# Will this change to a Trainium2 kernel pass its check?

The kernel runs 3 model parts in a row (beit, qwen317, starcoder3) on the 8 cores of one Trainium2 chip. It is written with Tile and Bass and kept as a source tree under src/, which a build step joins into one file. The check builds it, runs it in the instruction-level simulator with the race detector on, and compares the outputs with a reference. The source before the change passes.

## The change

~~~diff
--- a/src/schedule.py
+++ b/src/schedule.py
@@ -25,8 +25,8 @@
             at = beit_front(k)
             at, turned = beit_handover(k, at)
             at, *before = qwen_attention(k, at, turned)
-            at, y1_done = qwen_mlp(k, at, *before)
-            star_mlp(k, at, y1_done)
+            at, y0 = qwen_mlp(k, at, *before)
+            star_mlp(k, at, y0)
             finish(k)
         with tc.If(nc.sync.partition_id() == 0):
             for i in range(2):
@@ -168,76 +168,82 @@
 def qwen_mlp(k, at, attention_done, beit_down):
     nc, s, t = k.nc, k.s, k.t
     stream.issue(k, qwen.loads(k, 4, (s.got[13], 16)))
-    stream.issue(k, star.loads(k, 0, (attention_done, (s.got[14], 16))))
-    stream.issue(k, star.loads(k, 1, ()))
-    ups = []
-    for m in range(2):
-        w = at.w
-        for i in range(2):
-            for h in range(2):
-                q_mlp.block(k, w + i, w, m, i, h, 13 + m)
-                if m == i == h == 0:
-                    norm.table(k)
-                    at = q_tok.enter_finish(k, at, 1, 14)
-                    nc.gpsimd.wait_ge(s.got[14], 16)
-                    b_mlp.send(k, 12, (0, 1, 2), [beit_down])
-        at = at._replace(w=w + 2)
-        ups.append(w + 1)
-    stream.issue(k, star.loads(k, 2, ((s.pw, 2 * at.w),)))
-    stream.issue(k, star.loads(k, 3, ((s.got[18], 16),)))
-    nc.gpsimd.wait_ge(s.sent[12], 16)
-    for m in range(2):
-        at = q_mlp.down(k, at, m, ups[m], 10 + m)
-        q_attn.send(k, 15 + m, m, (at.w - 2, at.w - 1))
+    stream.issue(k, star.loads(k, 0, (attention_done,)))
+    stream.issue(k, star.loads(k, 1, ((s.got[15], 16),)))
+    w = at.w
+    for i in range(2):
+        for h in range(2):
+            q_mlp.block(k, w + i, w, 0, i, h, 13)
+            if i == h == 0:
+                norm.table(k)
+                at = q_tok.enter_finish(k, at, 1, 14)
+                nc.gpsimd.wait_ge(s.got[14], 16)
+                b_mlp.send(k, 12, (0, 1, 2), [beit_down])
+    at = q_mlp.down(k, at._replace(w=w + 2), 0, w + 1, 10)
+    q_attn.send(k, 15, 0, (at.w - 2, at.w - 1))
+    at = b_mlp.leave(k, at, (12,), (0, 1, 2))
+    by_done, w = (s.nd, at.dve), at.w
+    for h in range(2):
+        q_mlp.block(k, w, w, 1, 0, h, 14)
+    at = rows(k, at, t.by[:], t.brows[:], by_done, (by_act, by_act))
+    y0 = (at.n - 2, at.n - 1)
+    stream.issue(k, star.loads(k, 2, ((s.pw, 2 * w + 2),)))
+    q_mlp.block(k, w + 1, w, 1, 1, 0, 14)
+    norm.table(k)
+    n = at.n
+    at = s_tok.arrive_sum(k, q_tok.leave(k, at, 0, 15), 0, n)
+    step = [at]
+    def center():
+        step[0] = s_tok.arrive_center(k, step[0], 0)
+    q_mlp.block(k, w + 1, w, 1, 1, 1, 14, center)
+    at = s_tok.arrive_finish(k, step[0]._replace(w=w + 2), 0, 17)
+    stream.issue(k, star.loads(k, 3, ((s.pw, 2 * at.w), (s.got[17], 16))))
+    at = q_mlp.down(k, at, 1, w + 1, 11)
+    q_attn.send(k, 16, 1, (at.w - 2, at.w - 1))
     nc.gpsimd.wait_ge(s.pw, 2 * at.w)
     exchange.grant(k, 1)
-    norm.table(k)
-    at = b_mlp.leave(k, at, (12,), (0, 1, 2))
-    at = rows(k, at, t.by[:], t.brows[:], (s.nd, at.dve), (by_act, by_act))
-    y0 = (at.n - 2, at.n - 1)
-    for m in range(2):
-        warm(k, at.n, 3)
-        n = at.n
-        at = s_tok.arrive_sum(k, q_tok.leave(k, at, m, 15 + m), m, n)
-        warm(k, at.n, 3)
-        at = s_tok.arrive_center(k, at, m)
-        warm(k, at.n, 3)
-        at = s_tok.arrive_finish(k, at, m, 17 + m)
-    nc.gpsimd.wait_ge(s.got[18], 16)
-    publish(k, 19, k.y[0], t.brows[:], y0)
-    return at, (s.fn[n % 4], n // 4 + 1)
+    return at, y0
 def publish(k, x, y, out, ends):
     for n in ends:
         k.nc.gpsimd.wait_ge(k.s.fn[n % 4], n // 4 + 1)
     exchange.gather_rows(k, x, y[:, :].rearrange("(m r p) f -> m r p f", p=16, r=8), out)
-def star_mlp(k, at, y1_done):
+def star_mlp(k, at, y0):
     nc, s, t = k.nc, k.s, k.t
     w = at.w
-    for m in range(2):
-        for h in range(2):
-            s_mlp.block(k, w + m, m, h, 17 + m)
-        if m == 0:
-            at = rows(k, at, t.qy[:], t.qrows[:32, :2048], y1_done, (by_act, by_dve))
-            y1 = range(at.n - 4, at.n)
-            for n in y1[:2]:
-                nc.scalar.wait_ge(s.fn[n % 4], n // 4 + 1)
-            nc.scalar.copy(t.qrows[:32, 2048:], t.qrows[:32, :1024]).then_inc(s.res2, 1)
-    at = at._replace(w=w + 2)
+    for h in range(2):
+        s_mlp.block(k, w, 0, h, 17)
+    turned = at.n
+    at = s_mlp.turn(k, at._replace(w=w + 1), 0, w)
+    norm.table(k)
+    n = at.n
+    at = s_tok.arrive_sum(k, q_tok.leave(k, at, 1, 16), 1, n)
+    y1_done = (s.fn[n % 4], n // 4 + 1)
     for eng in (nc.scalar, nc.vector):
         for x in (15, 16):
             eng.wait_ge(s.sent[x], 16)
     nc.gpsimd.wait_ge(s.credit[1], 16)
+    at = s_tok.arrive_center(k, at, 1)
+    at = s_mlp.down(k, at, 0, 0, turned, 21)
+    nc.gpsimd.wait_ge(s.sent[12], 16)
+    at = s_tok.arrive_finish(k, at, 1, 18)
+    for i in (1, 2):
+        at = s_mlp.down(k, at, 0, i, turned, 21 + i)
+    publish(k, 19, k.y[0], t.brows[:], y0)
+    at = rows(k, at, t.qy[:], t.qrows[:32, :2048], y1_done, (by_act, by_dve))
+    for n in (at.n - 4, at.n - 3):
+        nc.scalar.wait_ge(s.fn[n % 4], n // 4 + 1)
+    nc.scalar.copy(t.qrows[:32, 2048:], t.qrows[:32, :1024]).then_inc(s.res2, 1)
+    publish(k, 20, k.y[1], t.qrows[:32, :2048], range(at.n - 4, at.n))
+    w = at.w
+    for h in range(2):
+        s_mlp.block(k, w, 1, h, 18)
     landed(k, nc.tensor, "sbias")
     nc.tensor.wait_ge(s.res2, 1)
-    for m in range(2):
-        n = at.n
-        at = s_mlp.turn(k, at, m, w + m)
-        for i in range(3):
-            at = s_mlp.down(k, at, m, i, n, 21 + 3 * m + i)
-            if m == 1:
-                at = s_tok.leave(k, at, 0, i, 21 + i, 27 + i)
-        if m == 0:
-            publish(k, 20, k.y[1], t.qrows[:32, :2048], y1)
+    turned = at.n
+    at = s_mlp.turn(k, at._replace(w=w + 1), 1, w)
+    for i in range(3):
+        at = s_mlp.down(k, at, 1, i, turned, 24 + i)
+        at = s_tok.leave(k, at, 0, i, 21 + i, 27 + i)
     for i in range(3):
         at = s_tok.leave(k, at, 1, i, 24 + i, 30 + i)
 
--- a/src/starcoder3/plan.py
+++ b/src/starcoder3/plan.py
@@ -8,7 +8,7 @@
     *stack(6_144, 0, 9, ("pick", [33, 32], BF)),
     *stack(Q, 4, 7, ("sup0_w", [128, 16, 768], BF)),
     *stack(arena.BEIT_W + 12_288, 5, 7, ("sup1_w", [128, 8, 768], BF)),
-    *stack(Q + 36_864, 6, 7, ("sdown_w", [128, 6, 3072], BF)),
+    *stack(Q + 24_576, 6, 7, ("sdown_w", [128, 6, 3072], BF)),
     *stack(A + 10_240, 5, 6, ("shall0", [128, 128, 24], BF)),
     *stack(A + 24_576, 5, 7, ("shall1", [128, 128, 24], BF)),
     *stack(A + 37_376, 5, 7, ("sx", [128, 32, 24], F32), ("shs", [128, 32, 24], BF)),
~~~

## Review

The change reorders qwen_mlp and star_mlp and moves sdown_w from Q + 36_864 to Q + 24_576. What do the lines of src/starcoder3/plan.py say about stages, tiles and their offsets around sdown_w?

~~~text
$ cat -n src/starcoder3/plan.py | sed -n '1,80p'
1	from src.common import arena
2	from src.common.arena import stack
3	from src.common.stream import by_features, by_rows
4	from src.common.types import BF, F32
5	A, Q = arena.ACTS, arena.QWEN_W
6	ROWS = [
7	    *stack(14_848, 0, 9, ("srow", [1, 768], BF)),
8	    *stack(6_144, 0, 9, ("pick", [33, 32], BF)),
9	    *stack(Q, 4, 7, ("sup0_w", [128, 16, 768], BF)),
10	    *stack(arena.BEIT_W + 12_288, 5, 7, ("sup1_w", [128, 8, 768], BF)),
11	    *stack(Q + 36_864, 6, 7, ("sdown_w", [128, 6, 3072], BF)),
12	    *stack(A + 10_240, 5, 6, ("shall0", [128, 128, 24], BF)),
13	    *stack(A + 24_576, 5, 7, ("shall1", [128, 128, 24], BF)),
14	    *stack(A + 37_376, 5, 7, ("sx", [128, 32, 24], F32), ("shs", [128, 32, 24], BF)),
15	    *stack(Q + 86_016, 6, 7, ("shr", [128, 2, 768], BF)),
16	    *stack(A, 7, 7, ("spart", [128, 2, 3072], BF), ("shidt", [128, 2, 768], BF)),
17	    *stack(A + 42_752, 7, 7, ("srows", [16, 6, 1024], BF)),
18	    *stack(Q + 73_728, 7, 7, ("sgot", [128, 2, 3072], BF)),
19	    *stack(arena.BEIT_W, 7, 7, *((f"sout{i}", [128, 1024], BF) for i in range(6))),
20	]
21	UNDER_OUT = ("qact", "qhr", "qhidt", "bqkv_w", "bo_w", "bup_w", "bdown_w", "sup1_w")
22	def loads(k, part, gates):
23	    up, t = k.ins["starcoder3_w_up"], k.t
24	    for gate in gates:
25	        k.nc.sync.wait_ge(*gate)
26	    if part == 0:
27	        yield "sup0", [d for h in range(2) for d in by_features(t.sup0_w[:, 8 * h:8 * h + 8, :], up, h)], None
28	    elif part == 1:
29	        yield "sup1", by_features(t.sup1_w, up, 2), None
30	        yield "sbias", [(t.qrows[32:33, :], k.ins["starcoder3_b_down"][:].unsqueeze(0))], None
31	    else:
32	        a, b = ((0, 4), (4, 6))[part - 2]
33	        yield f"sdown{part - 2}", by_rows(t.sdown_w[:, a:b], k.ins["starcoder3_w_down"][128 * a:128 * b, :], 1024), None
34	def up_weight(k, j, cols):
35	    return k.t.sup0_w[:, j, cols] if j < 16 else k.t.sup1_w[:, j - 16, cols]
~~~

plan.py line 11 puts sdown_w at Q + 36_864 for stages 6 to 7, and 6 x 3072 x 2 = 36_864 bytes, so the change makes it Q + 24_576 to Q + 61_440, right after sup0_w at line 9 (16 x 768 x 2 = 24_576). Line 11 alone does not show how stages and gates protect a tile. What do the lines of src/schedule.py from 1 on set out for imports, helpers and the order of the phases before qwen_mlp?

~~~text
$ cat -n src/schedule.py | sed -n '1,80p'
1	from types import SimpleNamespace
2	from src.beit import attention as b_attn, mlp as b_mlp, plan as beit, qkv as b_qkv, residual as b_res
3	from src.common import arena, consts, exchange, norm, sems, stream, vectors
4	from src.common.evac import by_act, by_dve
5	from src.common.gains import merge, scale
6	from src.common.rows import rows
7	from src.common.stream import landed
8	from src.common.types import At, BF, F32
9	from src.common.warm import warm
10	from src.qwen317 import attention as q_attn, mlp as q_mlp, plan as qwen, qkv as q_qkv, tables, tokens as q_tok
11	from src.starcoder3 import mlp as s_mlp, plan as star, tokens as s_tok
12	def run(tc, ins, outs):
13	    nc = tc.nc
14	    base = -(-nc.sbuf_base // 32) * 32
15	    with nc.sbuf_tensor("arena", [128, arena.SBUF // 2], BF), nc.psum_tensor("psum", [128, 4096], F32) as psum:
16	        t = arena.place(nc, base, consts.ROWS + beit.ROWS + qwen.ROWS + star.ROWS)
17	        k = SimpleNamespace(tc=tc, nc=nc, ins=ins, outs=outs, s=sems.take(tc), t=t, psum=psum, load={}, dmas=0)
18	        k.y = [nc.dram_tensor(f"y{i}", list(outs[i].shape), BF) for i in range(2)]
19	        done = {(k.s.end, 4): [v[:] for n, v in vars(t).items() if n[:4] != "sout" and n not in star.UNDER_OUT] + [psum[:, :]]}
20	        done |= {(k.s.got[21], 16): [getattr(t, n)[:] for n in star.UNDER_OUT]}
21	        done |= {(k.s.got[19 + i], 16): [k.y[i][:, :]] for i in range(2)}
22	        done |= {(k.s.got[27 + i], 16): [getattr(t, f"sout{i}")[:]] for i in range(6)}
23	        with tc.tile_critical(name="layers", done=done):
24	            begin(k)
25	            at = beit_front(k)
26	            at, turned = beit_handover(k, at)
27	            at, *before = qwen_attention(k, at, turned)
28	            at, y1_done = qwen_mlp(k, at, *before)
29	            star_mlp(k, at, y1_done)
30	            finish(k)
31	        with tc.If(nc.sync.partition_id() == 0):
32	            for i in range(2):
33	                nc.sync.dma_start(outs[i][:, :], k.y[i][:, :])
34	            for m in range(2):
35	                for i in range(3):
36	                    nc.sync.dma_start(outs[2][128 * m:128 * m + 128, 1024 * i:1024 * i + 1024], getattr(t, f"sout{3 * m + i}")[:])
37	def finish(k):
38	    nc, s = k.nc, k.s
39	    for x in range(33):
40	        if x not in (7, 9):
41	            nc.gpsimd.wait_ge(s.sent[x], 16)
42	    for c in range(2):
43	        nc.gpsimd.wait_ge(s.credit_sent[c], 16)
44	    for eng in (nc.tensor, nc.scalar, nc.vector, nc.gpsimd):
45	        eng.drain().then_inc(s.end, 1)
46	def begin(k):
47	    nc, s, t = k.nc, k.s, k.t
48	    stream.issue(k, beit.loads(k, 0))
49	    vectors.load(k, nc.scalar, s.vec, t.bvec, [f"beit_{n}" for n in beit.VECTORS[:2]])
50	    for i, n in enumerate("qkv"):
51	        nc.scalar.dma_start(t.bbias[:, i * 128:i * 128 + 128], k.ins[f"beit_b_{n}"][:].unsqueeze(0)).then_inc(s.vec, 16)
52	    norm.table(k)
53	    consts.build(k)
54	    nc.tensor.wait_ge(s.cp, 2)
55	    nc.tensor.wait_ge(s.cd, 6)
56	    warm(k, 0, 20)
57	    vectors.load(k, nc.gpsimd, s.vec2, t.bvec[:, 16:], [f"beit_{n}" for n in beit.VECTORS[2:]])
58	    nc.gpsimd.dma_start(t.brow[:], k.ins["beit_b_up"][:].unsqueeze(0)).then_inc(s.vec2, 16)
59	    vectors.load(k, nc.gpsimd, s.vec2, t.qvec, qwen.VECTORS)
60	    qwen.small(k, nc.gpsimd)
61	    nc.gpsimd.dma_start(t.srow[:], k.ins["starcoder3_b_up"][:].unsqueeze(0)).then_inc(s.vec2, 16)
62	    k.pid = nc.sync.partition_id()
63	    stream.issue(k, beit.loads(k, 1))
64	    stream.issue(k, qwen.loads(k, 0))
65	    stream.issue(k, beit.mlp_loads(k))
66	    stream.issue(k, qwen.loads(k, 1, (s.got[3], 16)))
67	    stream.issue(k, qwen.loads(k, 2, (s.got[8], 16)))
68	    stream.issue(k, qwen.loads(k, 3))
69	def beit_front(k):
70	    nc, s, t = k.nc, k.s, k.t
71	    at, turned = b_qkv.run(k, At())
72	    b_qkv.vectors(k)
73	    tables.vectors(k)
74	    at = b_res.start(k, at)
75	    nc.gpsimd.wait_ge(s.pn, at.n)
76	    exchange.grant(k, 0)
77	    nc.gpsimd.wait_ge(s.credit[0], 16)
78	    b_attn.ready(k, turned)
79	    return b_attn.run(k, at, (3, 4, 0, 1, 2), {3: (0, (3,)), 4: (1, (4,)), 2: (2, (0, 1, 2))}, {})
80	def beit_handover(k, at):
~~~

src/schedule.py line 10 names src/qwen317 as the package. Lines 12 to 36 show one tile_critical block with manual semaphores, and arena.place at line 16. Which Qwen tiles lie between Q + 24_576 and Q + 61_440, and in which stages, according to src/qwen317/plan.py?

~~~text
$ cat -n src/qwen317/plan.py | sed -n '1,80p'
1	from src.common import arena
2	from src.common.arena import stack
3	from src.common.stream import by_features, by_rows
4	from src.common.types import BF, F32
5	VECTORS = ("qwen317_g_a", "qwen317_g_m", "starcoder3_g_m", "starcoder3_b_m")
6	STARTS = (0, 16, 32, 56, 80)
7	A = arena.ACTS
8	ROWS = [
9	    *stack(4_096, 0, 9, ("qvec", [128, 80], BF), ("qvecf", [128, 80], F32), ("qms", [128, 2, 3], F32), ("qy", [128, 32, 16], BF)),
10	    *stack(arena.QWEN_W, 0, 3, ("qqkv_w", [128, 16, 512], BF), ("qo_w", [128, 2, 2048], BF)),
11	    *stack(arena.QWEN_W + 24_576, 0, 5, ("qgu_w", [128, 2, 16, 768], BF)),
12	    *stack(arena.QWEN_W + 73_728, 4, 5, ("qdown_w", [128, 6, 2048], BF)),
13	    *stack(arena.QWEN_W + 73_728, 2, 3, ("qn", [128, 2, 3, 128], F32), ("qsw", [128, 2, 3, 128], F32), ("qrot", [128, 2, 384], BF),
14	           ("qjunk", [128, 2, 3, 128], BF), ("qv", [128, 2, 3, 128], F32), ("qkt", [128, 3, 256], BF), ("qval", [128, 2, 128], BF),
15	           ("qp", [128, 4, 256], BF), ("qpts", [128, 2, 512], BF), ("qmix", [128, 2, 256], BF)),
16	    *stack(A + 62_720, 0, 3, ("qcg", [128, 2, 3, 128], F32), ("qsg", [128, 2, 3, 128], F32), ("qcs", [128, 2, 2, 64], BF), ("qg", [128, 2, 128], BF)),
17	    *stack(A + 62_720, 5, 9, ("qrows", [33, 3072], BF)),
18	    *stack(6_400, 2, 3, ("qz", [128, 256, 8], BF)),
19	    *stack(A + 42_752, 4, 5, ("qhall", [128, 256, 16], BF)),
20	    *stack(A + 50_944, 2, 5, ("qhs", [128, 32, 16], BF), ("qzs", [128, 32, 8], BF)),
21	    *stack(A + 52_480, 2, 6, ("qx", [128, 32, 16], F32)),
22	    *stack(A + 16_384, 3, 6, ("qgot", [128, 2, 2048], BF)),
23	    *stack(A + 30_720, 3, 6, ("qpart0", [128, 2048], BF)),
24	    *stack(A + 6_144, 3, 6, ("qpart1", [128, 2048], BF)),
25	    *stack(arena.BEIT_W, 5, 5, ("qact", [128, 2, 768], F32), ("qhr", [128, 2, 768], BF), ("qhidt", [128, 2, 768], BF)),
26	]
27	def loads(k, part, gate=None):
28	    ins, t = k.ins, k.t
29	    half = lambda i, n, h: by_features(t.qgu_w[:, i, 8 * h:8 * h + 8, :], ins[f"qwen317_w_{n}"], h)
30	    if part == 0:
31	        for n, a, b in (("q", 0, 256), ("k", 256, 384), ("v", 384, 512)):
32	            w = ins[f"qwen317_w_{n}"].rearrange("(h p j) n -> h p j n", p=128, j=8)
33	            yield f"qw{n}", [(t.qqkv_w[:, 8 * h:8 * h + 8, a:b], w[h]) for h in range(2)], gate
34	    elif part == 1:
35	        yield "qo_w", by_rows(t.qo_w, ins["qwen317_w_o"], 1024), gate
36	        yield "qwgate", half(0, "gate", 0) + half(0, "gate", 1), gate
37	    elif part < 4:
38	        yield f"qwup{part - 2}", half(1, "up", part - 2), gate
39	    else:
40	        yield "qdown", by_rows(t.qdown_w, ins["qwen317_w_down"], 1024), gate
41	def small(k, eng):
42	    ins, t, sem = k.ins, k.t, k.s.vec2
43	    for i, n in enumerate(("cos", "sin")):
44	        eng.dma_start(t.qcs[:, i], ins[f"qwen317_{n}"].rearrange("(m t) d -> t m d", t=128)).then_inc(sem, 16)
45	    for i, n in enumerate(("g_qn", "g_kn")):
46	        eng.dma_start(t.qg[:, i], ins[f"qwen317_{n}"][:].unsqueeze(0).to_broadcast([128, 128])).then_inc(sem, 16)
47	def vec(k, name):
48	    i = VECTORS.index(name)
49	    return k.t.qvecf[:, STARTS[i]:STARTS[i + 1]]
50	def part(k, m):
51	    return (k.t.qpart0, k.t.qpart1)[m]
~~~

qgu_w (line 11) spans Q + 24_576 to Q + 73_728, gate half first, so new sdown0 covers the whole gate part and sdown1 the first up half. Open: sdown loads against q_mlp.block, shidt and spart over shall0 and qpart1, the moved sent[12] wait. Which engines and PSUM banks do block and down in src/qwen317/mlp.py use?

~~~text
$ cat -n src/qwen317/mlp.py | sed -n '1,80p'
1	from src.common.arena import narrow16, wide
2	from src.common.evac import by_act, by_dve
3	from src.common.matmul import accumulate, accumulate_begin, flip
4	from src.common.stream import landed
5	from src.common.types import AF, OP
6	from src.qwen317.plan import part
7	def block(k, w, w_gate, m, i, h, x, between=None):
8	    nc, s, t = k.nc, k.s, k.t
9	    bank, cols = wide(k, w)[:, 512 * h:512 * h + 384], slice(384 * h, 384 * h + 384)
10	    if h == 0:
11	        nc.tensor.wait_ge(s.got[x], 16)
12	        landed(k, nc.tensor, *(("qwgate",), ("qwup0", "qwup1"))[i])
13	        nc.tensor.wait_ge(s.fw[w % 2], 2 * (w // 2))
14	    left, right = lambda j: t.qhall[:, m * 128:m * 128 + 128, j], lambda j: t.qgu_w[:, i, j, cols]
15	    if between is not None:
16	        accumulate_begin(k, bank, left, right, 8)
17	        between()
18	    accumulate(k, bank, left, right, 16, first=8 * (between is not None)).then_inc(s.pw, 1)
19	    if i == 0:
20	        nc.scalar.wait_ge(s.pw, 2 * w + 1 + h)
21	        nc.scalar.activation(t.qact[:, m, cols], bank, AF.Silu).then_inc(s.fw[w % 2], 1)
22	    else:
23	        nc.vector.wait_ge(s.fw[w_gate % 2], 2 * (w_gate // 2) + 2)
24	        nc.vector.wait_ge(s.pw, 2 * w + 1 + h)
25	        nc.vector.tensor_tensor(t.qhr[:, m, cols], t.qact[:, m, cols], bank, op=OP.mult).then_inc(s.fw[w % 2], 1)
26	def down(k, at, m, made, sent):
27	    nc, s, t, n = k.nc, k.s, k.t, at.n
28	    nc.tensor.wait_ge(s.fw[made % 2], 2 * (made // 2) + 2)
29	    flip(k, n, t.qhr[:, m, :], 6)
30	    by_dve(k, t.qhidt[:, m, :], narrow16(k, n)[:, :768], (s.pn, n + 1), s.fn[n % 4])
31	    landed(k, nc.tensor, "qdown")
32	    nc.tensor.wait_ge(s.fn[n % 4], n // 4 + 1)
33	    nc.scalar.wait_ge(s.sent[sent], 16)
34	    nc.vector.wait_ge(s.sent[sent], 16)
35	    for i in range(2):
36	        w = at.w + i
37	        nc.tensor.wait_ge(s.fw[w % 2], 2 * (w // 2))
38	        for h in range(2):
39	            cols, half = slice(1024 * i + 512 * h, 1024 * i + 512 * h + 512), slice(512 * h, 512 * h + 512)
40	            accumulate(k, wide(k, w)[:, half], lambda c: t.qhidt[:, m, c * 128:c * 128 + 128], lambda c: t.qdown_w[:, c, cols], 6).then_inc(s.pw, 1)
41	            (by_act if h else by_dve)(k, part(k, m)[:, cols], wide(k, w)[:, half], (s.pw, 2 * w + 1 + h), s.fw[w % 2])
42	    return at._replace(n=n + 1, w=at.w + 2)
~~~

Line 9 gives block a wide bank half per h; line 18 counts s.pw once per block, so pw 2w + 2 follows both gate halves of slot w. Which BEiT tiles share bytes with sup1_w, spart, shidt, srows and shall0, and until which stage?

~~~text
$ cat -n src/beit/plan.py | sed -n '1,75p'
1	from concourse import bass
2	from src.common import arena
3	from src.common.arena import stack
4	from src.common.stream import by_features, by_rows
5	from src.common.types import BF, F32
6	VECTORS = ("g_a", "b_a", "b_o", "ls_a", "g_m", "b_m", "b_down", "ls_m")
7	ROWS = [
8	    *stack(1_920, 0, 9, ("bvec", [128, 64], BF), ("bvecf", [128, 64], F32), ("lsbo", [128, 8], F32), ("lsbd", [128, 8], F32),
9	           ("mx", [128, 4], F32), ("rs", [128, 4], F32), ("nsum", [128, 48], F32), ("nrstd", [128, 48], F32),
10	           ("bst", [128, 2, 2, 6], F32), ("bmv", [128, 5, 2], F32), ("brs", [128, 5], F32), ("brow", [1, 512], BF)),
11	    *stack(arena.BEIT_W, 0, 1, ("bqkv_w", [128, 3, 8, 128], BF), ("bo_w", [128, 1024], BF)),
12	    *stack(arena.BEIT_W + 8_192, 0, 4, ("bup_w", [128, 8, 512], BF), ("bdown_w", [128, 4, 1024], BF)),
13	    *stack(arena.ACTS, 0, 0, ("bx", [128, 5, 1024], BF), ("bh0", [128, 8, 640], BF), ("bxn", [128, 2, 1024], BF)),
14	    *stack(arena.ACTS, 1, 5, ("bgot_r", [128, 3, 1024], BF)),
15	    *stack(arena.ACTS + 6_144, 1, 2, ("bgot_l", [128, 2, 1024], BF)),
16	    *stack(arena.ACTS + 10_240, 1, 4, ("bhall_r", [128, 384, 8], BF)),
17	    *stack(arena.ACTS + 16_384, 1, 2, ("bhall_l", [128, 256, 8], BF)),
18	    *stack(arena.ACTS + 20_480, 1, 1, ("bpts", [128, 2, 640], BF), ("bmix", [128, 128], BF)),
19	    *stack(arena.ACTS + 24_576, 0, 4, ("bpart_r", [128, 3, 1024], BF)),
20	    *stack(arena.ACTS + 30_720, 0, 2, ("bpart_l", [128, 2, 1024], BF)),
21	    *stack(arena.ACTS + 34_816, 0, 5, ("bxt", [128, 80, 8], F32)),
22	    *stack(arena.ACTS + 37_376, 0, 4, ("bhs", [128, 80, 8], BF)),
23	    *stack(arena.ACTS + 38_656, 0, 1, ("bqkv", [128, 5, 384], BF), ("bqkt", [128, 3, 640], BF), ("bpos", [128, 2, 1152], BF), ("bp", [128, 2, 2, 640], BF)),
24	    *stack(arena.ACTS + 38_656, 2, 4, ("bhr", [128, 2, 512], BF), ("bhidt", [128, 2, 512], BF)),
25	    *stack(arena.ACTS + 56_064, 0, 0, ("bxr", [80, 1024], BF), ("bbias", [1, 384], BF)),
26	    *stack(12_288, 0, 0, ("bbiasf", [128, 384], F32)),
27	    *stack(arena.ACTS + 56_064, 1, 7, ("nx", [128, 512], F32), ("nsq", [128, 512], F32)),
28	    *stack(16_384, 2, 9, ("by", [128, 80, 8], BF)),
29	    *stack(arena.ACTS + 60_160, 5, 9, ("brows", [80, 1024], BF)),
30	]
31	def loads(k, part):
32	    ins, t = k.ins, k.t
33	    x = lambda m: (f"bx{m}", [(t.bx[:, m, :], ins["beit_x"][m * 128:m * 128 + 128, :])], None)
34	    if part == 0:
35	        yield x(0)
36	        yield x(1)
37	        for i, n in enumerate("qkv"):
38	            yield f"bw{n}", [(t.bqkv_w[:, i], ins[f"beit_w_{n}"].rearrange("(p j) n -> p j n", j=8))], None
39	        for m in range(2, 5):
40	            yield x(m)
41	        return
42	    yield "bxr", [(t.bxr[16 * m:16 * m + 16, :], ins["beit_x"][bass.ds(k.pid * 16 + m * 128, 16), :]) for m in range(5)], None
43	    rows = [ins["beit_pos_bias"][e:e + 1, 0:1152] for e in range(2)]
44	    yield "bpos", [(t.bpos[:, e, :], bass.AP(row.tensor, row.offset, [[1, 128], [1, 1152]])) for e, row in enumerate(rows)], None
45	    yield "bo_w", [(t.bo_w[:], ins["beit_w_o"][:, :])], None
46	def mlp_loads(k):
47	    ins, t = k.ins, k.t
48	    yield "bup_w", by_features(t.bup_w, ins["beit_w_up"], 0), None
49	    yield "bdown_w", by_rows(t.bdown_w, ins["beit_w_down"], 1024), None
50	def vec(k, name, f32=True):
51	    i = VECTORS.index(name)
52	    return (k.t.bvecf if f32 else k.t.bvec)[:, 8 * i:8 * i + 8]
53	def tiles_of(k, name, tiles):
54	    last = tiles[0] >= 3
55	    whole = getattr(k.t, f"{name}_{'l' if last else 'r'}")[:]
56	    size = whole.shape[1] // (2 if last else 3)
57	    a = tiles[0] - 3 * last
58	    return whole[:, a * size:(a + len(tiles)) * size, :]
~~~

bpart_r (line 19) holds A + 24_576 to A + 30_720 until stage 4, the bytes of shall1; likely the moved sent[12] wait guards it. bhall_r (line 16) lies under shall0, bdown_w (line 12) under sup1_w. What does place check, in src/common/arena.py?

~~~text
$ cat -n src/common/arena.py | sed -n '1,80p'
1	from types import SimpleNamespace
2	from src.common.types import BF, F32
3	SBUF = 212_640
4	FIXED, BEIT_W, ACTS, QWEN_W = 0, 18_432, 43_008, 113_664
5	def stack(offset, born, dies, *items):
6	    rows = []
7	    for name, shape, dtype in items:
8	        size = 4 if dtype is F32 else 2
9	        for d in shape[1:]:
10	            size *= d
11	        rows.append((name, shape, dtype, offset, -(-size // 32) * 32, born, dies))
12	        offset += -(-size // 32) * 32
13	    return rows
14	def check(rows):
15	    for i, (name, _, _, at, size, born, dies) in enumerate(rows):
16	        assert at + size <= SBUF, (name, at + size)
17	        for other, _, _, at2, size2, born2, dies2 in rows[:i]:
18	            assert name != other and (at + size <= at2 or at2 + size2 <= at or dies < born2 or dies2 < born), (name, other)
19	def place(nc, base, rows):
20	    check(rows)
21	    return SimpleNamespace(**{name: nc.alloc_sbuf_tensor_at(name, shape, dtype, offset=base + at) for name, shape, dtype, at, *_ in rows})
22	def wide(k, w):
23	    return k.psum[:, w % 2 * 1024:w % 2 * 1024 + 1024]
24	def narrow(k, n):
25	    b = 4 + n % 4
26	    return k.psum[:, b * 512:b * 512 + 512]
27	def narrow16(k, n):
28	    return narrow(k, n).bitcast(BF)
~~~

check bounds each tile by SBUF and lets two tiles share bytes where their stage numbers do not overlap; it looks at no gate or semaphore. Which engines, slots, waits and sends do arrive_sum, arrive_center, arrive_finish and leave in src/starcoder3/tokens.py use?

~~~text
$ cat -n src/starcoder3/tokens.py | sed -n '1,80p'
1	from src.common import exchange, norm
2	from src.common.arena import wide
3	from src.common.evac import by_act, by_dve
4	from src.common.types import OP
5	from src.qwen317.plan import vec
6	from src.qwen317.tokens import spread
7	def arrive_sum(k, at, m, n):
8	    nc, s, t = k.nc, k.s, k.t
9	    own = slice(16 * m, 16 * m + 16)
10	    nc.gpsimd.wait_ge(s.fn[n % 4], n // 4 + 1)
11	    nc.gpsimd.tensor_copy(t.sx[:, own, 16:], t.qy[:, own, :8]).then_inc(s.res, 1)
12	    nc.vector.tensor_copy(t.sx[:, own, :16], t.qy[:, own, :]).then_inc(s.nd, 1)
13	    nc.vector.wait_ge(s.res, m + 1)
14	    return norm.ln_sum(k, at._replace(dve=at.dve + 1), t.sx[:, own, :])
15	def arrive_center(k, at, m):
16	    return norm.ln_center(k, at, k.t.sx[:, 16 * m:16 * m + 16, :], 3072)
17	def arrive_finish(k, at, m, x):
18	    nc, s, t = k.nc, k.s, k.t
19	    own = slice(16 * m, 16 * m + 16)
20	    at = norm.ln_finish(k, at, vec(k, "starcoder3_g_m"), vec(k, "starcoder3_b_m"), 3072, 1, t.shs[:, own, :])
21	    nc.gpsimd.wait_ge(s.nd, at.dve)
22	    exchange.gather(k, x, spread((t.shall0, t.shall1)[m][:]), t.shs[:, own, :].rearrange("p (m t) c -> p m (t c)", t=16))
23	    return at
24	def leave(k, at, m, i, x_in, x_out):
25	    nc, s, t, w = k.nc, k.s, k.t, at.w
26	    nc.tensor.wait_ge(s.fw[w % 2], 2 * (w // 2))
27	    for last in (False, True):
28	        if last:
29	            nc.tensor.wait_ge(s.got[x_in], 16)
30	        for h in range(2):
31	            bank = wide(k, w)[:16, 512 * h:512 * h + 512]
32	            cols = slice(1024 * i + 512 * h, 1024 * i + 512 * h + 512)
33	            if last:
34	                nc.tensor.matmul(bank, t.sel[:], t.sgot[:, m, cols], start=False, stop=True).then_inc(s.pw, 1)
35	            else:
36	                nc.tensor.matmul(bank, t.pick[:, 16 * m:16 * m + 16], t.qrows[:, cols], start=True, stop=False)
37	    for h in range(2):
38	        half = slice(512 * h, 512 * h + 512)
39	        (by_act if h else by_dve)(k, t.srows[:, 3 * m + i, half], wide(k, w)[:16, half], (s.pw, 2 * w + 1 + h), s.fw[w % 2])
40	    nc.gpsimd.wait_ge(s.fw[w % 2], 2 * (w // 2) + 2)
41	    exchange.gather_tokens(k, x_out, getattr(t, f"sout{3 * m + i}")[:], t.srows[:, 3 * m + i, :])
42	    return at._replace(w=w + 1)
~~~

In tokens.py (lines 8 to 23) arrive_finish gathers shs into remote shall0 or shall1. Which tiles, slots, waits and increments do block, turn and down in src/starcoder3/mlp.py use?

~~~text
$ cat -n src/starcoder3/mlp.py | sed -n '1,80p'
1	from src.common import exchange
2	from src.common.arena import narrow16, wide
3	from src.common.evac import by_act, by_dve
4	from src.common.matmul import accumulate, flip
5	from src.common.stream import landed
6	from src.common.types import AF
7	from src.starcoder3.plan import up_weight
8	def block(k, w, m, h, x):
9	    nc, s, t = k.nc, k.s, k.t
10	    bank, cols = wide(k, w)[:, 512 * h:512 * h + 384], slice(384 * h, 384 * h + 384)
11	    if h == 0:
12	        nc.tensor.wait_ge(s.got[x], 16)
13	        landed(k, nc.tensor, "sup0", "sup1")
14	        nc.tensor.wait_ge(s.fw[w % 2], 2 * (w // 2))
15	    accumulate(k, bank, lambda j: (t.shall0, t.shall1)[m][:, :, j], lambda j: up_weight(k, j, cols), 24, t.srow[:, cols]).then_inc(s.pw, 1)
16	    nc.scalar.wait_ge(s.pw, 2 * w + 1 + h)
17	    nc.scalar.activation(t.shr[:, m, cols], bank, AF.Gelu_apprx_tanh).then_inc(s.fw[w % 2], 1)
18	def turn(k, at, m, made):
19	    n = at.n
20	    k.nc.tensor.wait_ge(k.s.fw[made % 2], 2 * (made // 2) + 2)
21	    flip(k, n, k.t.shr[:, m, :], 6)
22	    by_dve(k, k.t.shidt[:, m, :], narrow16(k, n)[:, :768], (k.s.pn, n + 1), k.s.fn[n % 4])
23	    return at._replace(n=n + 1)
24	def down(k, at, m, i, turned, x):
25	    nc, s, t, w = k.nc, k.s, k.t, at.w
26	    landed(k, nc.tensor, "sdown0", "sdown1")
27	    nc.tensor.wait_ge(s.fn[turned % 4], turned // 4 + 1)
28	    nc.tensor.wait_ge(s.fw[w % 2], 2 * (w // 2))
29	    for h in range(2):
30	        cols, half = slice(1024 * i + 512 * h, 1024 * i + 512 * h + 512), slice(512 * h, 512 * h + 512)
31	        accumulate(k, wide(k, w)[:, half], lambda c: t.shidt[:, m, c * 128:c * 128 + 128], lambda c: t.sdown_w[:, c, cols], 6).then_inc(s.pw, 1)
32	        (by_act if h else by_dve)(k, t.spart[:, m, cols], wide(k, w)[:, half], (s.pw, 2 * w + 1 + h), s.fw[w % 2])
33	    nc.gpsimd.wait_ge(s.fw[w % 2], 2 * (w // 2) + 2)
34	    piece = slice(1024 * i, 1024 * i + 1024)
35	    exchange.scatter(k, x, t.sgot[:, m:m + 1, piece], t.spart[:, m:m + 1, piece])
36	    return at._replace(w=w + 1)
~~~

In mlp.py (lines 8 to 36) turn writes shidt by DVE after a PE flip, and down fills spart through wide. Which engine sends, which semaphores rise, and which waits guard sources and targets in src/common/exchange.py?

~~~text
$ cat -n src/common/exchange.py | sed -n '1,75p'
1	def scatter(k, x, out, in_):
2	    return k.nc.gpsimd.remote_dma_broadcast_einops(
3	        out, in_, remote_sem=k.s.got[x], local_sem=k.s.sent[x], rearrange="R (S p) m f -> S (R p) m f", sizes={"p": 16})
4	def gather(k, x, out, in_):
5	    return k.nc.gpsimd.remote_dma_broadcast_einops(
6	        out, in_, remote_sem=k.s.got[x], local_sem=k.s.sent[x], repeat="R p m f -> S p m R f")
7	def gather_rows(k, x, out, in_):
8	    return k.nc.gpsimd.remote_dma_broadcast_einops(
9	        out, in_, remote_sem=k.s.got[x], local_sem=k.s.sent[x], repeat="R (m p) f -> S m R p f", sizes={"p": 16})
10	def gather_tokens(k, x, out, in_):
11	    return k.nc.gpsimd.remote_dma_broadcast_einops(
12	        out, in_, remote_sem=k.s.got[x], local_sem=k.s.sent[x], repeat="R p f -> S (R p) f")
13	def grant(k, c):
14	    return k.nc.gpsimd.remote_sem_update_broadcast(remote_sem=k.s.credit[c], local_sem=k.s.credit_sent[c])
~~~

exchange.py lines 1 to 14 put all five helpers on gpsimd, the sends raising got[x] remotely and sent[x] locally, with no wait of their own. Which slots, gates and sends do enter_finish, leave and spread use in src/qwen317/tokens.py?

~~~text
$ cat -n src/qwen317/tokens.py | sed -n '1,80p'
1	from src.common import exchange, norm
2	from src.common.matmul import fold
3	from src.common.types import OP
4	from src.qwen317.plan import vec
5	def arrive(k, at, x, y):
6	    nc, s, t = k.nc, k.s, k.t
7	    at = norm.rms_finish(k, at, y, None, 1024, 0, t.qzs[:])
8	    nc.gpsimd.wait_ge(s.nd, at.dve)
9	    exchange.gather(k, x, spread(t.qz[:]), t.qzs[:].rearrange("p (m t) c -> p m (t c)", t=16))
10	    nc.vector.tensor_copy(t.qx[:].rearrange("p t (h j) -> p t h j", h=2), y.unsqueeze(2).to_broadcast([128, 32, 2, 8])).then_inc(s.nd, 1)
11	    return at._replace(dve=at.dve + 1)
12	def enter_sum(k, at, m, x):
13	    nc, s, t, n = k.nc, k.s, k.t, at.n
14	    own = slice(16 * m, 16 * m + 16)
15	    nc.tensor.wait_ge(s.got[x], 16)
16	    sums = fold(k, n, [t.qgot[:, m, :]], 16)
17	    nc.vector.wait_ge(s.nd, at.dve)
18	    nc.vector.wait_ge(s.pn, n + 1)
19	    nc.vector.tensor_tensor(t.qx[:, own, :], t.qx[:, own, :], sums, op=OP.add).then_inc(s.fn[n % 4], 1)
20	    nc.vector.wait_ge(s.fn[n % 4], n // 4 + 1)
21	    return norm.rms_sum(k, at._replace(n=n + 1), t.qx[:, own, :])
22	def enter_finish(k, at, m, x):
23	    nc, s, t = k.nc, k.s, k.t
24	    own = slice(16 * m, 16 * m + 16)
25	    at = norm.rms_finish(k, at, t.qx[:, own, :], vec(k, "qwen317_g_m"), 2048, 0, t.qhs[:, own, :])
26	    nc.gpsimd.wait_ge(s.nd, at.dve)
27	    exchange.gather(k, x, spread(t.qhall[:])[:, m:m + 1], t.qhs[:, own, :].rearrange("p (m t) c -> p m (t c)", t=16))
28	    return at
29	def leave(k, at, m, x_in):
30	    nc, s, t, n = k.nc, k.s, k.t, at.n
31	    own = slice(16 * m, 16 * m + 16)
32	    nc.tensor.wait_ge(s.got[x_in], 16)
33	    sums = fold(k, n, [t.qgot[:, m, :]], 16)
34	    nc.vector.wait_ge(s.pn, n + 1)
35	    nc.vector.tensor_tensor(t.qy[:, own, :], t.qx[:, own, :], sums, op=OP.add).then_inc(s.fn[n % 4], 1)
36	    nc.vector.wait_ge(s.fn[n % 4], n // 4 + 1)
37	    return at._replace(n=n + 1)
38	def spread(hall):
39	    return hall.rearrange("p (m r t) c -> p m r (t c)", r=8, t=16)
~~~

tokens.py leave waits got[x_in] on the tensor engine, then folds. Which tiles, banks, engines and sources do leave, send and the earlier phases of src/beit/mlp.py touch, and where is got[12] awaited?

~~~text
$ cat -n src/beit/mlp.py | sed -n '1,80p'
1	from src.beit import residual
2	from src.beit.plan import tiles_of, vec
3	from src.common import exchange, norm
4	from src.common.arena import narrow, narrow16, wide
5	from src.common.evac import by_act, by_dve
6	from src.common.matmul import accumulate, flip, fold
7	from src.common.stream import landed
8	from src.common.types import AF
9	def own(k, tiles):
10	    return slice(16 * tiles[0], 16 * tiles[-1] + 16)
11	def enter_sum(k, at, x_in, tiles):
12	    nc, t, n, o = k.nc, k.t, at.n, own(k, tiles)
13	    for x in x_in:
14	        nc.tensor.wait_ge(k.s.got[x], 16)
15	    sums = fold(k, n, [tiles_of(k, "bgot", (m,))[:, 0, :] for m in tiles], 8)
16	    at = residual.add(k, at._replace(n=n + 1), n, sums, "ls_a", o.start, o.stop, t.bxt[:, o, :])
17	    return norm.ln_sum(k, at, t.bxt[:, o, :])
18	def enter_center(k, at, tiles):
19	    return norm.ln_center(k, at, k.t.bxt[:, own(k, tiles), :], 1024)
20	def enter_finish(k, at, tiles):
21	    o = own(k, tiles)
22	    at = norm.ln_finish(k, at, vec(k, "g_m"), vec(k, "b_m"), 1024, 0, k.t.bhs[:, o, :])
23	    return residual.add_bias(k, at, o.start, o.stop), at.dve
24	def gather(k, x, tiles, step):
25	    k.nc.gpsimd.wait_ge(k.s.nd, step)
26	    exchange.gather(k, x, tiles_of(k, "bhall", tiles).rearrange("p (m r t) c -> p m r (t c)", r=8, t=16),
27	                    k.t.bhs[:, own(k, tiles), :].rearrange("p (m t) c -> p m (t c)", t=16))
28	def up(k, at, m, x):
29	    nc, s, t, n = k.nc, k.s, k.t, at.n
30	    nc.tensor.wait_ge(s.got[x], 16)
31	    landed(k, nc.tensor, "bup_w")
32	    nc.tensor.wait_ge(s.fn[n % 4], n // 4)
33	    accumulate(k, narrow(k, n), lambda j: tiles_of(k, "bhall", (m,))[:, :, j], lambda j: t.bup_w[:, j, :], 8, t.brow[:]).then_inc(s.pn, 1)
34	    return at._replace(n=n + 1)
35	def activate(k, i, n, after=None):
36	    nc, s = k.nc, k.s
37	    if after is not None:
38	        nc.scalar.wait_ge(s.pn, after + 1)
39	    nc.scalar.wait_ge(s.pn, n + 1)
40	    nc.scalar.activation(k.t.bhr[:, i % 2, :], narrow(k, n), AF.Gelu_apprx_tanh).then_inc(s.fn[n % 4], 1)
41	def turn(k, at, i, made):
42	    n = at.n
43	    k.nc.tensor.wait_ge(k.s.fn[made % 4], made // 4 + 1)
44	    flip(k, n, k.t.bhr[:, i % 2, :], 4)
45	    by_dve(k, k.t.bhidt[:, i % 2, :], narrow16(k, n)[:, :512], (k.s.pn, n + 1), k.s.fn[n % 4])
46	    return at._replace(n=n + 1)
47	def down(k, at, m, i, turned, sent):
48	    nc, s, t, w = k.nc, k.s, k.t, at.w
49	    landed(k, nc.tensor, "bdown_w")
50	    nc.tensor.wait_ge(s.fn[turned % 4], turned // 4 + 1)
51	    nc.tensor.wait_ge(s.fw[w % 2], 2 * (w // 2))
52	    for h in range(2):
53	        cols = slice(h * 512, h * 512 + 512)
54	        accumulate(k, wide(k, w)[:, cols], lambda c: t.bhidt[:, i % 2, c * 128:c * 128 + 128], lambda c: t.bdown_w[:, c, cols], 4).then_inc(s.pw, 1)
55	        (nc.scalar if h else nc.vector).wait_ge(s.sent[sent], 16)
56	        (by_act if h else by_dve)(k, tiles_of(k, "bpart", (m,))[:, 0, cols], wide(k, w)[:, cols], (s.pw, 2 * w + 1 + h), s.fw[w % 2])
57	    return at._replace(w=w + 1)
58	def send(k, x, tiles, ends):
59	    for w in ends:
60	        k.nc.gpsimd.wait_ge(k.s.fw[w % 2], 2 * (w // 2) + 2)
61	    exchange.scatter(k, x, tiles_of(k, "bgot", tiles), tiles_of(k, "bpart", tiles))
62	def leave(k, at, x_in, tiles):
63	    t, n, o = k.t, at.n, own(k, tiles)
64	    for x in x_in:
65	        k.nc.tensor.wait_ge(k.s.got[x], 16)
66	    sums = fold(k, n, [tiles_of(k, "bgot", (m,))[:, 0, :] for m in tiles], 8)
67	    return residual.add(k, at._replace(n=n + 1), n, sums, "ls_m", o.start, o.stop, t.by[:, o, :])
~~~

mlp.py leave (lines 62 to 67) makes the tensor engine wait for got[12], which chains got[12] into later work; beit_down and attention_done are still unseen. What do lines 159 to 175 of src/schedule.py hand to qwen_mlp, and what stood there before?

~~~text
$ cat -n src/schedule.py | sed -n '159,238p'
159	        at = q_attn.project(k, at, m, n, 10 + m)
160	    done = (s.pw, 2 * at.w)
161	    at = q_tok.enter_finish(k, at, 0, 13)
162	    n = at.n
163	    at = b_mlp.up(k, at, 2, 4)
164	    b_mlp.activate(k, 4, n, before)
165	    at = mlp_down(k, at, 2, 4, n, 2)
166	    sent = at.w - 1
167	    return q_tok.enter_sum(k, at, 1, 11), done, sent
168	def qwen_mlp(k, at, attention_done, beit_down):
169	    nc, s, t = k.nc, k.s, k.t
170	    stream.issue(k, qwen.loads(k, 4, (s.got[13], 16)))
171	    stream.issue(k, star.loads(k, 0, (attention_done, (s.got[14], 16))))
172	    stream.issue(k, star.loads(k, 1, ()))
173	    ups = []
174	    for m in range(2):
175	        w = at.w
176	        for i in range(2):
177	            for h in range(2):
178	                q_mlp.block(k, w + i, w, m, i, h, 13 + m)
179	                if m == i == h == 0:
180	                    norm.table(k)
181	                    at = q_tok.enter_finish(k, at, 1, 14)
182	                    nc.gpsimd.wait_ge(s.got[14], 16)
183	                    b_mlp.send(k, 12, (0, 1, 2), [beit_down])
184	        at = at._replace(w=w + 2)
185	        ups.append(w + 1)
186	    stream.issue(k, star.loads(k, 2, ((s.pw, 2 * at.w),)))
187	    stream.issue(k, star.loads(k, 3, ((s.got[18], 16),)))
188	    nc.gpsimd.wait_ge(s.sent[12], 16)
189	    for m in range(2):
190	        at = q_mlp.down(k, at, m, ups[m], 10 + m)
191	        q_attn.send(k, 15 + m, m, (at.w - 2, at.w - 1))
192	    nc.gpsimd.wait_ge(s.pw, 2 * at.w)
193	    exchange.grant(k, 1)
194	    norm.table(k)
195	    at = b_mlp.leave(k, at, (12,), (0, 1, 2))
196	    at = rows(k, at, t.by[:], t.brows[:], (s.nd, at.dve), (by_act, by_act))
197	    y0 = (at.n - 2, at.n - 1)
198	    for m in range(2):
199	        warm(k, at.n, 3)
200	        n = at.n
201	        at = s_tok.arrive_sum(k, q_tok.leave(k, at, m, 15 + m), m, n)
202	        warm(k, at.n, 3)
203	        at = s_tok.arrive_center(k, at, m)
204	        warm(k, at.n, 3)
205	        at = s_tok.arrive_finish(k, at, m, 17 + m)
206	    nc.gpsimd.wait_ge(s.got[18], 16)
207	    publish(k, 19, k.y[0], t.brows[:], y0)
208	    return at, (s.fn[n % 4], n // 4 + 1)
209	def publish(k, x, y, out, ends):
210	    for n in ends:
211	        k.nc.gpsimd.wait_ge(k.s.fn[n % 4], n // 4 + 1)
212	    exchange.gather_rows(k, x, y[:, :].rearrange("(m r p) f -> m r p f", p=16, r=8), out)
213	def star_mlp(k, at, y1_done):
214	    nc, s, t = k.nc, k.s, k.t
215	    w = at.w
216	    for m in range(2):
217	        for h in range(2):
218	            s_mlp.block(k, w + m, m, h, 17 + m)
219	        if m == 0:
220	            at = rows(k, at, t.qy[:], t.qrows[:32, :2048], y1_done, (by_act, by_dve))
221	            y1 = range(at.n - 4, at.n)
222	            for n in y1[:2]:
223	                nc.scalar.wait_ge(s.fn[n % 4], n // 4 + 1)
224	            nc.scalar.copy(t.qrows[:32, 2048:], t.qrows[:32, :1024]).then_inc(s.res2, 1)
225	    at = at._replace(w=w + 2)
226	    for eng in (nc.scalar, nc.vector):
227	        for x in (15, 16):
228	            eng.wait_ge(s.sent[x], 16)
229	    nc.gpsimd.wait_ge(s.credit[1], 16)
230	    landed(k, nc.tensor, "sbias")
231	    nc.tensor.wait_ge(s.res2, 1)
232	    for m in range(2):
233	        n = at.n
234	        at = s_mlp.turn(k, at, m, w + m)
235	        for i in range(3):
236	            at = s_mlp.down(k, at, m, i, n, 21 + 3 * m + i)
237	            if m == 1:
238	                at = s_tok.leave(k, at, 0, i, 21 + i, 27 + i)
~~~

Lines 160 to 167 show attention_done as the s.pw count after project and beit_down as a wide slot; the old wait on sent[12] stands at line 188. got[21] declares sup1_w done (schedule.py line 20) while the new block m = 1 follows send 21; lines 31 to 36 of src/schedule.py read k.y and sout afterwards, not sup1_w. Does the changed kernel pass on all 8 cores with the race detector on?

## Verdict

1. The change finishes and sends Qwen half 0 first, sets StarCoder arrival 0 among the blocks of Qwen half 1, puts arrival 1 into star_mlp, moves sdown_w to Q + 24_576, changes the load gates (load 0 loses got[14], load 1 gains got[15]) and defers the gpsimd wait on sent[12].
2. sdown0 covers Q + 24_576 to Q + 49_152, the gate half of qgu_w. s.pw 2w + 2 follows the last gate block. sdown1 ends at Q + 61_440 inside the up half; s.pw 2 * at.w follows the last up block. Closed.
3. sup1_w over bdown_w: got[15] follows the tensor engine's BEiT down pass. sup0_w keeps attention_done. Closed.
4. spart half 0 and shidt half 0 overlie bgot_r and shall0, whose tensor-engine reads come earlier; sent[15] and sent[16] still precede spart. Remote sgot keeps credit[1]. Closed.
5. Weightiest: gather 18 writes remote shall1 over bpart_r, the source of send 12, while sent[12] is awaited locally only. Each core waits for got[12] in leave before send 16, and got[16] precedes gather 18, so every piece has landed. That the detector counts arrival as the end of the source read is likely, not read: open, weighed small.
6. Waits on got[16], got[17] and credit[1] depend on earlier sends; no cycle was found. The early done= entry for sup1_w has no later user seen.

Forecast: passes.

## The check

~~~text
tile_stack_beit_qwen317_starcoder3.py: 33 modules, 1315 lines
Relative error of output 0 in the simulator: 3.371e-03
Relative error of output 1 in the simulator: 4.970e-03
Relative error of output 2 in the simulator: 5.536e-03
1 passed
~~~

## What the pass rests on

The changed kernel passes with relative errors of 3.371e-03, 4.970e-03 and 5.536e-03. sdown0 now fills the gate half of qgu_w, and the sync queue holds its load behind s.pw 2w + 2. Ahead of that gate stands got[15], which says nothing of the gate blocks of m = 1. Does the check fail when this one gate is taken away?

The gate s.pw 2w + 2 on star load 2 holds the sdown0 DMAs until both gate blocks of m = 1 have read qgu_w at Q + 24_576 to Q + 49_152, exactly the bytes of sdown_w chunks 0 to 3. Without it the sync queue waits for got[15] and for earlier loads of the ring, neither of which follows those matmuls. The DMA writes and the tensor-engine reads then have no order, so the race detector should report a RaceCondition on these bytes.

~~~diff
--- a/src/schedule.py
+++ b/src/schedule.py
@@ -187,7 +187,7 @@
         q_mlp.block(k, w, w, 1, 0, h, 14)
     at = rows(k, at, t.by[:], t.brows[:], by_done, (by_act, by_act))
     y0 = (at.n - 2, at.n - 1)
-    stream.issue(k, star.loads(k, 2, ((s.pw, 2 * w + 2),)))
+    stream.issue(k, star.loads(k, 2, ()))
     q_mlp.block(k, w + 1, w, 1, 1, 0, 14)
     norm.table(k)
     n = at.n
~~~

The check likely fails with a data race, a RaceCondition between an sdown_w load on the sync queue and a gate matmul of q_mlp.block reading qgu_w; a conflicting read is the less likely form.

~~~text
tile_stack_beit_qwen317_starcoder3.py: 33 modules, 1315 lines
E   concourse.bass_interp.WorkerRaceCondition: Worker process crashed during simulation: 4 (exit code 1), 7 (exit code 1)
E   Worker 4 raised bass_rust.RaceCondition: Single-core race (core 3)
E   WRITE(timed_kernel/sdown_w_182) without proper synchronization with prior op READ(timed_kernel/qgu_w_150) which is PE instruction #742, but this WRITE is only synchronized with PE instructions through #717. The current op is SDMA packets on HWDGE queue of SP (qSPDynamicHW) engines 0,1,2,3,4,5,6,7,8,9,10,11,12,13,14,15 (#107 on engine 0).
E   Prior Instruction I-2236 :  PE Matmult wait:S[fw1]>=28 out=[dt.float32@psum_set+1024:[[4096, 128], [1, 384]]] in=[dt.bfloat16@timed_kernel/qgu_w_150_set:[[24576, 128], [1, 384]], dt.bfloat16@timed_kernel/qhall_168_set+2048:[[4096, 128], [16, 128]]] start_tensor_calc=True stop_tensor_calc=False tile_size=(128, 128) tile_position=(0, 0)  layer=timed_kernel
E   Current Instruction I-2296 :  SP DMACopy wait:S[ld7]>=160 out=[dt.bfloat16@timed_kernel/sdown_w_182_set:[[18432, 128], [1, 1024]]] in=[dt.bfloat16@starcoder3_w_down_set:[[3072, 128], [1, 1024]]] queue=qSPDynamicHW mode=Copy oob_is_err=True cce_op=AluOpType.bypass single_packet=False ant_dge_precooked=True  update:S[ld7]+=16 layer=timed_kernel
E   Prior READ AP: PhysicalAccessPattern(ap=[[24576, 128], [1, 384]], offset=0, dtype=dt.bfloat16, dynamic_ap_info=None, memref='timed_kernel/qgu_w_150', memsetref='timed_kernel/qgu_w_150_set', shape_register=None, bass_ap=None)
E   Current WRITE AP: PhysicalAccessPattern(ap=[[18432, 128], [1, 1024]], offset=0, dtype=dt.bfloat16, dynamic_ap_info=None, memref='timed_kernel/sdown_w_182', memsetref='timed_kernel/sdown_w_182_set', shape_register=None, bass_ap=None)
E   Shadow view of prior READ:1003
E   Shadow view of current WRITE:1239
E   Prior Instruction Traceback:
E     File "test_sim_stack_beit_qwen317_starcoder3.py", line 1161, in test_tile_stack_beit_qwen317_starcoder3
E       _rtest()
E     File "test_sim_stack_beit_qwen317_starcoder3.py", line 867, in test_tile_stack_beit_qwen317_starcoder3
E       _ret = tile_stack_beit_qwen317_starcoder3_kernel(tc, ins, outs)
E     File "src/main.py:14, in tile_stack_beit_qwen317_starcoder3_kernel
E       schedule__run(tc, ins, outs)
E     File "src/schedule.py:28, in schedule__run
E       at, y0 = schedule__qwen_mlp(k, at, *before)
E     File "src/schedule.py:187, in schedule__qwen_mlp
E       qwen317_mlp__block(k, w, w, 1, 0, h, 14)
E     File "src/qwen317/mlp.py:18, in qwen317_mlp__block
E       common_matmul__accumulate(k, bank, left, right, 16, first=8 * (between is not None)).then_inc(s.pw, 1)
E     File "src/common/matmul.py:5, in common_matmul__accumulate
E       last = nc.tensor.matmul(out, left(j), right(j), start=j == 0, stop=j == n - 1 and row is None)
E   Current Instruction Traceback:
E     File "test_sim_stack_beit_qwen317_starcoder3.py", line 1161, in test_tile_stack_beit_qwen317_starcoder3
E       _rtest()
E     File "test_sim_stack_beit_qwen317_starcoder3.py", line 867, in test_tile_stack_beit_qwen317_starcoder3
E       _ret = tile_stack_beit_qwen317_starcoder3_kernel(tc, ins, outs)
E     File "src/main.py:14, in tile_stack_beit_qwen317_starcoder3_kernel
E       schedule__run(tc, ins, outs)
E     File "src/schedule.py:28, in schedule__run
E       at, y0 = schedule__qwen_mlp(k, at, *before)
E     File "src/schedule.py:190, in schedule__qwen_mlp
E       common_stream__issue(k, starcoder3_plan__loads(k, 2, ()))
E     File "src/common/stream.py:11, in common_stream__issue
E       nc.sync.dma_start(dst, src).then_inc(ring[i % common_sems__LOADS], 16)
E   caused by RuntimeError: in instruction I-2296: OpDebugInfo(OpDebugInfoData { op_name: None, tensorizer_id: None, filename: Some("tile_stack_beit_qwen317_starcoder3.py"), lineno: Some(111), bass_funcname: Some("common_stream__issue"), kernel_name: Some("test_tile_stack_beit_qwen317_starcoder3:timed_kernel"), 
E   (The other workers' errors are in this exception's `raised`, and on stderr.)
1 failed
~~~

## Why

In src/starcoder3/plan.py the change puts sdown_w at Q + 24_576, so the sdown0 load (chunks 0 to 3) fills the gate half of qgu_w. In src/schedule.py the sync queue holds that load until s.pw reaches 2w + 2, the count after both gate blocks of m = 1. The changed kernel passed. With only this gate removed, the race detector reported a RaceCondition on core 3: a DMACopy writing sdown_w, synchronized with PE only through #717, against PE matmul #742 of q_mlp.block reading qgu_w. The runs do not isolate the other orders, such as the later sent[12] wait. To carry away: the sdown0 load over qgu_w held where its s.pw gate covered the matmuls reading the overwritten bytes, and raced in the changed kernel without that gate.

Read before the verdict: src/starcoder3/plan.py:1-80, src/schedule.py:1-80, src/qwen317/plan.py:1-80, src/qwen317/mlp.py:1-80, src/beit/plan.py:1-75, src/common/arena.py:1-80, src/starcoder3/tokens.py:1-80, src/starcoder3/mlp.py:1-80, src/common/exchange.py:1-75, src/qwen317/tokens.py:1-80, src/beit/mlp.py:1-80, src/schedule.py:159-238.
